# Will this change to a Trainium2 kernel pass its check?

The kernel runs 3 model parts in a row (fnetl, yuan, dsdec) on the 8 cores of one Trainium2 chip. It is written with Tile and Bass and kept as a source tree under src/, which a build step joins into one file. The check builds it, runs it in the instruction-level simulator with the race detector on, and compares the outputs with a reference. The source before the change passes.

## The change

~~~diff
--- a/src/common/norms.py
+++ b/src/common/norms.py
@@ -7,18 +7,18 @@
     first = out.start_partition()
     half = k.sb["minus_half"][first : first + rows, 0:1].to_broadcast([rows, cols])
     k.nc.gpsimd.tensor_tensor(out, out, half, op=ALU.pow)
-def added_stats(k, v, parts, extra, small, eps):
-    nc = k.nc
-    rows = v.shape[0]
-    stats = small[:, 4:16].rearrange("p (c s) -> p c s", c=2)
+def chunk_stats(small):
+    return small[:, 4:16].rearrange("p (c s) -> p c s", c=2)
+def added(k, v, parts, extra, small):
     for c, part in enumerate(parts):
         cols = slice(c * CHUNK, (c + 1) * CHUNK)
-        nc.vector.tensor_tensor(v[:, cols], part, extra[:, cols], op=ALU.add)
-        nc.vector.bn_stats(stats[:, c, :], v[:, cols])
-    moments, rstd = small[:rows, 0:2], small[:rows, 2:3]
-    nc.vector.bn_aggr(moments, stats)
-    rsqrt(k, rstd, moments[:, 1:2], eps)
-    return moments[:, 0:1], rstd
+        k.nc.vector.tensor_tensor(v[:, cols], part, extra[:, cols], op=ALU.add)
+        k.nc.vector.bn_stats(chunk_stats(small)[:, c, :], v[:, cols])
+def moments(k, small, eps):
+    mean_var, rstd = small[:, 0:2], small[:, 2:3]
+    k.nc.vector.bn_aggr(mean_var, chunk_stats(small))
+    rsqrt(k, rstd, mean_var[:, 1:2], eps)
+    return mean_var[:, 0:1], rstd
 def centered_gain(nc, out, v, mean, gain):
     nc.vector.scalar_tensor_tensor(out, v, mean, gain, op0=ALU.subtract, op1=ALU.mult)
 def scaled_bias(nc, out, v, rstd, bias):
--- a/src/common/setup.py
+++ b/src/common/setup.py
@@ -3,7 +3,7 @@
 from src.common.steps import STEP
 from src.common.types import BF16, CORES, F32, P
 from src.fnetl.config import HALF, TILES
-LANDINGS = {"bulk0": 5632, "bulk1": 4608}
+LANDINGS = {"bulk0": 5120, "bulk1": 4608}
 def bufs():
     end = STEP["end"]
     return [
@@ -12,6 +12,7 @@
         Buf("land.parts", (P, CORES, thin.WIDTH), BF16, 0, end, landing=True),
         Buf("land.rows", (P, CORES, 2, thin.T), BF16, 0, end, landing=True),
         Buf("land.squares", (CORES, thin.T), F32, 0, end, landing=True),
+        Buf("gate", (1, 32), BF16, 0, end),
         Buf("zeros", (P, 512), BF16, 0, end),
         Buf("minus_half", (P, 1), F32, 0, end),
         Buf("ones", (P, P), F32, 0, end),
--- a/src/common/stream.py
+++ b/src/common/stream.py
@@ -26,6 +26,8 @@
     def __init__(self, kit, loads):
         self.kit, self.loads, self.turn = kit, list(loads), 0
         self.ring = [kit.tc.alloc_semaphore(f"stream{i}") for i in range(RING)]
+    def gate(self, arrived):
+        self.kit.nc.sync.dma_start(out=self.kit.sb["gate"][:, :], in_=arrived)
     def pump(self, step):
         kit, batch = self.kit, []
         while self.loads and self.loads[0].step <= step:
--- a/src/common/vectors.py
+++ b/src/common/vectors.py
@@ -16,7 +16,7 @@
     Row("dsdec_cos", 32, 1, 512, 32),
     Row("dsdec_sin", 32, 1, 544, 32),
 ]
-COLUMNS = [("fnetl_g_a0", 8), ("fnetl_b_a0", 8), ("fnetl_b_m0up", 4), ("yuan_g_a", 16), ("dsdec_cos", 1), ("dsdec_sin", 1)]
+COLUMNS = [("fnetl_g_a0", 8), ("fnetl_b_a0", 8), ("fnetl_b_m0up", 4), ("dsdec_cos", 1), ("dsdec_sin", 1)]
 OWN = ("yuan_g_m", "dsdec_g_a", "dsdec_g_m")
 TOTAL = sum(n for _, n in COLUMNS)
 def bufs():
--- a/src/fnetl/handover.py
+++ b/src/fnetl/handover.py
@@ -6,9 +6,7 @@
     own = slice(0, HALF)
     norm, rows = small[own, 32:33], small[own, 34:35]
     norms.mean_square(nc, k.sb["f.v2"][own, :], y[own, :], norm, D**-0.5)
-    ps = k.ps.flip(banks[:1])
-    for d in range(DK):
-        nc.tensor.transpose(ps[:, d * HALF : (d + 1) * HALF], y[own, d * P : (d + 1) * P], k.ident[own, own])
+    ps = turned(k, y[own, :].rearrange("q (p d) -> q d p", d=DK), banks[0])
     norms.rsqrt(k, rows, norm, EPS)
     nc.vector.tensor_copy(src[:].bitcast(BF16)[:, : DK * HALF], ps[:, : DK * HALF])
     diag = k.sb["f.diag"]
@@ -17,4 +15,16 @@
     nc.tensor.matmul(ps[:, :], k.sb["ones"][own, :], diag[:], start=True, stop=True)
     nc.vector.tensor_copy(src[:, DK * HALF // 2 :], ps[:, :])
     k.ex.gather(k.sb["y.in"][:], src[:], "R p n -> S p R n")
+def turned(k, rows, bank):
+    own, ps = slice(0, HALF), k.ps.flip((bank,))
+    for d in range(DK):
+        k.nc.tensor.transpose(ps[:, d * HALF : (d + 1) * HALF], rows[:, d, :], k.ident[own, own])
+    return ps
+def send_residual(k, bank):
+    rows = k.sb["f.own"]
+    ps = turned(k, k.sb["f.y"][:HALF, :].rearrange("q (d p) -> q d p", d=DK), bank)
+    view = ps[:, : DK * HALF].rearrange("p (d q) -> p d q", d=DK)
+    k.nc.vector.tensor_copy(rows[:, :DK, :], view)
+    k.nc.scalar.copy(rows[:, DK:, :], view)
+    k.ex.scatter(k.sb["y.resT"][:], rows[:], "R p (S m) t -> S p m R t")
 
--- a/src/fnetl/mlp.py
+++ b/src/fnetl/mlp.py
@@ -1,5 +1,5 @@
 from src.common.types import ACT, P
-from src.fnetl.config import BLOCK, DK, HALF, HK, TILES, TOKENS
+from src.fnetl.config import BASE, BLOCK, DK, HALF, HK, TILES, TOKENS
 def by_core(ap):
     view = ap.rearrange("p (r q) -> p r q", q=HALF)
     return view[:, :, :32].rearrange("p r (j q) -> p r j q", q=BLOCK), view[:, :, 32:]
@@ -7,7 +7,8 @@
     full = ap[:, : 16 * BLOCK].rearrange("p (j r q) -> p r j q", r=8, q=BLOCK)
     return full, ap[:, 16 * BLOCK :].rearrange("p (r q) -> p r q", r=8)
 def up(k, par, banks):
-    nc, x1T, hT, w = k.nc, k.sb["f.x1T." + par], k.sb["f.hT." + par], k.sb["f.wup"]
+    nc, hT, w = k.nc, k.sb["f.hT." + par], k.sb["f.wup"]
+    x1T = k.sb["f.x1T"][:, :, list(BASE).index(par)]
     for m in range(HK):
         ps = k.ps.next(banks)
         for d in range(DK):
--- a/src/fnetl/norm1.py
+++ b/src/fnetl/norm1.py
@@ -3,7 +3,9 @@
 from src.fnetl.config import BASE, DK, EPS, HALF, HK, ROWS
 def run(k, mixed):
     nc, v, xhat = k.nc, k.sb["f.v"], k.sb["f.xhat"]
-    mean, rstd = norms.added_stats(k, v[:], [m[:, :] for m in mixed], k.sb["f.xres"], k.sb["f.small"][:ROWS, 0:16], EPS)
+    small = k.sb["f.small"][:ROWS, 0:16]
+    norms.added(k, v[:], [m[:, :] for m in mixed], k.sb["f.xres"], small)
+    mean, rstd = norms.moments(k, small, EPS)
     half = DK // 2 * P
     for cols in (slice(0, half), slice(half, 2 * half)):
         nc.vector.tensor_scalar(xhat[:, cols], v[:, cols], mean, rstd, op0=ALU.subtract, op1=ALU.mult)
@@ -11,8 +13,7 @@
     view = ps[:, : DK * ROWS].rearrange("p (d r) -> p d r", d=DK)
     for copy, (i, base) in zip((nc.vector.tensor_copy, nc.scalar.copy), enumerate(BASE.values())):
         copy(k.sb["f.src1"][:, i], view[:, :, base : base + HALF])
-    for par in BASE:
-        send(k, par)
+    k.ex.gather(k.sb["f.x1T"][:].rearrange("p r i d t -> p r (i d t)"), flat(k.sb["f.src1"]), "R p n -> S p R n")
 def turned(k):
     xhat = k.sb["f.xhat"]
     ps = k.ps.flip((0,))
@@ -34,8 +35,8 @@
             nc.scalar.mul(w[:, d, :], w[:, d, :], gain[:, d : d + 1])
         else:
             nc.vector.tensor_scalar_mul(w[:, d, :], w[:, d, :], gain[:, d : d + 1])
-def send(k, par):
-    k.ex.gather(k.sb["f.x1T." + par][:], k.sb["f.src1"][:, list(BASE).index(par)], "R p k t -> S p R k t")
+def flat(tile):
+    return tile[:].rearrange("p i d t -> p (i d t)")
 def residual(k):
     v, res, small = k.sb["f.v"], k.sb["f.res"], k.sb["f.small"]
     mean, rstd = small[:ROWS, 0:1], small[:ROWS, 2:3]
--- a/src/fnetl/norm2.py
+++ b/src/fnetl/norm2.py
@@ -13,9 +13,15 @@
         out.append(ps[own(par), :])
     return out
 def run(k, par, parts):
+    added(k, par, parts)
+    normed(k, par)
+def added(k, par, parts):
+    rows = own(par)
+    norms.added(k, k.sb["f.v2"][rows, :], parts, k.sb["f.res"][rows, :], k.sb["f.small"][rows, 16:32])
+def normed(k, par):
     nc, rows = k.nc, own(par)
-    v, y, res, small, affine = (k.sb["f." + n] for n in ("v2", "y", "res", "small", "affine2"))
-    mean, rstd = norms.added_stats(k, v[rows, :], parts, res[rows, :], small[rows, 16:32], EPS)
+    v, y, affine = (k.sb["f." + n] for n in ("v2", "y", "affine2"))
+    mean, rstd = norms.moments(k, k.sb["f.small"][rows, 16:32], EPS)
     norms.centered_gain(nc, v[rows, :], v[rows, :], mean, affine[rows, 0, :])
     norms.scaled_bias(nc, y[rows, :], v[rows, :], rstd, affine[rows, 1, :])
 def landings(nc):
--- a/src/fnetl/plan.py
+++ b/src/fnetl/plan.py
@@ -4,7 +4,6 @@
 from src.common.stream import Load, pieces, tiles
 from src.common.types import BF16, F32, P
 from src.fnetl.config import BASE, DK, HALF, HK, ROWS, T, TI, TILES, TOKENS
-X1 = {"odd": ("land.bulk0", 0), "even": ("land.bulk0", 3072)}
 X2 = {"odd": ("land.bulk1", 0), "even": ("land.bulk0", 0)}
 def bufs():
     def b(name, shape, dtype, born, dies, on=("", 0)):
@@ -17,7 +16,7 @@
         b("aT", (P, DK, 2 * ROWS), BF16, "dft", "dft"),
         *(b(f"{n}{i}", (P, 2, 1024), BF16, "start", "dft") for n in ("cosd", "sind") for i in range(DK // 2)),
         b("gain1", (ROWS, 1024), BF16, "start", "norm1"),
-        b("affine2", (ROWS, 2, 1024), BF16, "start", "o"),
+        b("affine2", (ROWS, 2, 1024), BF16, "start", "query"),
         b("bias", (ROWS, 1024), F32, "start", "norm1"),
         b("wup", (P, DK, 512), BF16, "start", "down"),
         b("wdn", (P, HK, 1024), BF16, "start", "norm2"),
@@ -25,17 +24,18 @@
         b("xhat", (ROWS, 1024), BF16, "norm1", "norm1"),
         b("res", (ROWS, 1024), F32, "norm1", "o"),
         b("src1", (P, 2, DK, HALF), BF16, "norm1", "down"),
-        b("small", (P, 64), F32, "norm1", "o"),
+        b("small", (P, 64), F32, "norm1", "query"),
         b("bup", (P, HK), F32, "dft", "down"),
         b("shift", (P, DK), BF16, "dft", "norm1"),
-        b("v2", (ROWS, 1024), F32, "norm2", "o"),
-        b("y", (ROWS, 1024), BF16, "norm2", "gate"),
+        b("v2", (ROWS, 1024), F32, "norm2", "query"),
+        b("y", (ROWS, 1024), BF16, "norm2", "end"),
         b("over", (P, 200), F32, "norm2", "over"),
+        b("own", (P, 2 * DK, HALF), BF16, "norm2", "over"),
         b("diag", (HALF, HALF), F32, "norm2", "over"),
     ]
+    out.append(b("x1T", (P, 8, 2, DK, HALF), BF16, "start", "down", ("land.bulk0", 0)))
     for par in BASE:
         out += [
-            b("x1T." + par, (P, 8, DK, HALF), BF16, "start", "down", on=X1[par]),
             b("hT." + par, (P, HK, TOKENS), BF16, "up", "norm2"),
             b("part." + par, (P, len(TILES), 1024), BF16, "down", "att"),
             b("recv." + par, (P, len(TILES), 1024), BF16, "start", "over", on=X2[par]),
--- a/src/schedule.py
+++ b/src/schedule.py
@@ -36,15 +36,16 @@
     vectors.run(k)
 def fnet(k):
     norm1.run(k, dft.features(k))
-    k.stream.pump(STEP["norm1"])
     norm1.fold(k, 2)
     norm1.residual(k)
     prepare.masks(k)
     prepare.swap(k)
     cache.pads(k)
     cache.rotation(k)
-    k.warm(3)
+    k.warm(6)
     order.run(mlp.up(k, "odd", (0, 1, 2, 3)))
+    k.stream.gate(k.sb["f.hT.odd"][:1, 0, :32])
+    k.stream.pump(STEP["norm1"])
     order.run(mlp.down(k, "odd", (0, 1, 2, 3)))
     order.run(mlp.up(k, "even", FILL))
     norm2.run(k, "odd", norm2.sums(k, "odd", (0, 1)))
@@ -52,9 +53,10 @@
     k.filler.fill(3.5)
     handover.send(k, (2, 3))
     order.run(prepare.fold(k))
+    handover.send_residual(k, 0)
     k.filler.finish("down.even")
-    prepare.tables(k, 0)
-    k.warm(3)
+    prepare.tables(k, 1)
+    k.warm(1.5)
 def yuan(k):
     qkv.run(k)
     for j in range(3):
@@ -67,55 +69,57 @@
     k.stream.pump(STEP["att"])
     order.run(attend.bulk_softmax(k, scored))
     k.nc.scalar.preload_act_table(ACT.Silu)
-    k.warm(3)
+    k.warm(2)
     k.stream.pump(STEP["o"])
     order.run(attend.bulk_mix(k, scored, (6, 7, 4, 5)))
     k.filler.add("o.bulk", bulk_o.project(k, FILL))
-    k.filler.fill(1.5)
+    k.filler.fill(2.4)
     thin_path.attended(k, (0, 1))
-    parts = norm2.sums(k, "even", (2, 3))
+    norm2.added(k, "even", norm2.sums(k, "even", (2, 3)))
     k.filler.finish("o.bulk")
-    norm2.run(k, "even", parts)
-    norm2.store(k, "even")
     order.run(cache.turn_up_keys(k, FILL))
     thin_path.gate_up(k, (0, 1))
     k.stream.pump(STEP["mlp"])
+    k.warm(1.2)
+    thin_path.down(k, (2, 3))
     order.run(cache.turn_cache(k, 0, FILL))
-    thin_path.down(k, (2, 3))
+    thin_path.finish(k, (0, 1))
     order.run(bulk_o.attended(k, (4, 5, 6)))
-    thin_path.finish(k, (0, 1))
+    bulk_o.send(k)
 def dsdec(k):
     k.stream.pump(STEP["sum"])
     order.run(cache.turn_cache(k, 1, FILL))
     query.run(k, (0, 1, 2, 3))
+    norm2.normed(k, "even")
     k.stream.pump(STEP["query"])
     order.run(bulk_mlp.token_norms(k, (4, 5)))
     k.filler.add("gate_up", bulk_mlp.gate_up(k, FILL))
     order.run(cache.turn_cache(k, 2, FILL))
     newtoken.run(k, 3)
+    k.filler.fill(2)
     dsdec_attend.queries(k, 0)
-    k.filler.fill(2)
     scored = dsdec_attend.scores(k, 1)
     total = dsdec_attend.soften(k, *scored)
     k.filler.fill(2)
     dsdec_attend.flip(k, (0, 3))
     dsdec_attend.mix(k, total, 1)
     k.stream.pump(STEP["mix"])
-    k.filler.fill(6)
+    k.filler.fill(7)
     finish.mixed(k, (0, 2, 3))
     finish.project(k, 1)
-    k.filler.fill(6)
+    k.filler.fill(8)
     finish.attended(k, (0, 2))
-    k.filler.fill(6)
+    k.filler.fill(8)
     finish.gate_up(k, (0, 1))
     k.filler.fill(2)
     finish.down(k, (2, 3))
     k.filler.finish("gate_up")
     k.filler.add("down", bulk_mlp.down(k, FILL))
-    k.filler.fill(2)
-    norm2.store(k, "odd")
+    k.filler.fill(6)
     finish.output(k, (0, 1))
+    for par in ("odd", "even"):
+        norm2.store(k, par)
+    k.filler.finish("down")
     norm2.output(k)
-    k.filler.finish("down")
     order.run(bulk_mlp.output(k, (4, 5, 6, 7)))
 
--- a/src/yuan/bulk_o.py
+++ b/src/yuan/bulk_o.py
@@ -1,5 +1,6 @@
 from src.common.types import ACT, CORES, P
 from src.yuan.config import BULK, HEADS
+from src.yuan.thin_path import own_residual
 def project(k, banks):
     nc, mixT, wo, part = k.nc, k.sb["y.mixT"], k.sb["y.wo"], k.sb["y.partb"]
     for m in range(16):
@@ -20,7 +21,7 @@
 def attended(k, banks):
     nc, x2T, x2g, sq = k.nc, k.sb["y.x2T"], k.sb["y.x2g"], k.sb["y.sq"]
     for m in range(2):
-        ps = own_sum(k, k.sb["y.recvb"], m, banks[m], k.sb["y.resT"][:, m, :BULK])
+        ps = own_sum(k, k.sb["y.recvb"], m, banks[m], own_residual(k)[:, m, :BULK])
         gain = k.cols["yuan_g_m own"][:, m : m + 1]
         nc.vector.tensor_scalar_mul(x2g[:, m, :], ps[:, :], gain)
         nc.scalar.activation(sq[:, m, :], ps[:, :], ACT.Square)
@@ -31,7 +32,7 @@
         nc.tensor.matmul(sums[:, :], k.sb["one_bf"][:], sq[:, m, :], start=m == 0, stop=m == 1)
     nc.scalar.copy(k.sb["y.ssrow"][:], sums[:, :])
     yield 0.3
+def send(k):
     k.ex.gather(k.sb["y.ss"][:], k.sb["y.ssrow"][:], "R p t -> S (R p) t")
-    k.ex.gather(k.sb["y.xall"][:], x2g[:], "R p m t -> S p R m t")
-    yield 0
+    k.ex.gather(k.sb["y.xall"][:], k.sb["y.x2g"][:], "R p m t -> S p R m t")
 
--- a/src/yuan/plan.py
+++ b/src/yuan/plan.py
@@ -8,11 +8,13 @@
     def b(name, shape, dtype, born, dies, landing=False, on=""):
         return Buf("y." + name, shape, dtype, STEP[born], STEP[dies], landing, on)
     return [
-        b("w3", (P, DK, 3, 256), BF16, "norm1", "qkv"),
-        b("whigh", (P, DK, 3, 256), BF16, "norm1", "over"),
-        b("tmp", (P, 2, 2, 768), F32, "down", "over"),
+        b("w3", (P, 3, DK, 256), BF16, "norm1", "qkv"),
+        b("whigh", (P, 3, DK, 256), BF16, "norm1", "over"),
+        b("tmp", (P, 2, 2, 3, 256), F32, "down", "over"),
+        b("gain", (P, 2, DK), F32, "down", "over"),
         b("cs", (P, 3, 2, P), BF16, "norm1", "over"),
         b("csT", (P, 2, T), F32, "over", "qkv"),
+        b("ga", (P, 2, DK), BF16, "norm1", "over"),
         b("swap", (P, P), BF16, "norm1", "qkv"),
         b("rope", (P, 3, T), F32, "qkv", "o"),
         b("plain", (P, 2, T), BF16, "qkv", "qkv"),
@@ -40,7 +42,7 @@
         b("s", (P, HALF), BF16, "mlp", "mlp"),
         b("hid", (P, HALF), BF16, "mlp", "mlp"),
         b("hidT", (P, BLOCKS, 64), BF16, "mlp", "sum"),
-        b("resT", (P, 2, T), BF16, "qkv", "sum"),
+        b("resT", (P, 2, CORES, 40), BF16, "start", "sum", True),
         b("partb", (P, 16, BULK), BF16, "o", "sum"),
         b("partd", (P, 16, BULK), BF16, "end", "end"),
         b("recvb", (P, CORES, 2, BULK), BF16, "start", "sum", on="land.bulk1"),
@@ -65,11 +67,16 @@
         out.append(Load("y." + buf, parts, STEP[step]))
     def qkv(half):
         rows = slice(half * DK * P, (half + 1) * DK * P)
-        return lambda t, ins: [(t[:, :, i, :], tiles(ins["yuan_" + n][rows, :])) for i, n in enumerate(("w_q", "w_k", "w_v"))]
+        return lambda t, ins: [(t[:, i], by_eight(ins["yuan_" + n][rows, :])) for i, n in enumerate(("w_q", "w_k", "w_v"))]
+    def by_eight(ap):
+        return ap.rearrange("(p k) n -> p k n", k=DK)
+    def gains(t, ins):
+        return [(t[:], ins["yuan_g_a"][:].rearrange("(half p k) -> p half k", half=2, k=DK))]
     def rotary(t, ins):
         tables = [(i, ins["yuan_" + n]) for i, n in enumerate(("cos", "sin"))]
         full = [(t[:, :2, i, :64], table[: 2 * P, :].rearrange("(t p) f -> p t f", p=P)) for i, table in tables]
         return full + [(t[: T - 2 * P, 2, i, :64], table[2 * P :, :]) for i, table in tables]
+    load("ga", gains)
     load("w3", qkv(0))
     load("whigh", qkv(1))
     load("cs", rotary)
--- a/src/yuan/prepare.py
+++ b/src/yuan/prepare.py
@@ -1,15 +1,14 @@
 from src.common.types import ALU, P
 from src.yuan.config import DK, MASKED, T, TILES
 def fold(k):
-    nc, w3, high, tmp, gain = k.nc, k.sb["y.w3"], k.sb["y.whigh"], k.sb["y.tmp"], k.cols["yuan_g_a"]
+    nc, w3, high, tmp, gain = k.nc, k.sb["y.w3"], k.sb["y.whigh"], k.sb["y.tmp"], k.sb["y.gain"]
+    nc.gpsimd.tensor_copy(gain[:], k.sb["y.ga"][:])
     for d in range(DK):
-        low, up = tmp[:, d % 2, 0, :], tmp[:, d % 2, 1, :]
-        nc.scalar.mul(low, flat(w3[:, d]), gain[:, d : d + 1])
-        nc.scalar.mul(up, flat(high[:, d]), gain[:, DK + d : DK + d + 1])
-        nc.gpsimd.tensor_tensor(flat(w3[:, d]), low, up, op=ALU.add)
+        low, up = tmp[:, d % 2, 0], tmp[:, d % 2, 1]
+        nc.scalar.mul(low, w3[:, :, d, :], gain[:, 0, d : d + 1])
+        nc.scalar.mul(up, high[:, :, d, :], gain[:, 1, d : d + 1])
+        nc.gpsimd.tensor_tensor(w3[:, :, d, :], low, up, op=ALU.add)
         yield 0
-def flat(ap):
-    return ap.rearrange("p m n -> p (m n)")
 def tables(k, bank):
     nc, cs, csT = k.nc, k.sb["y.cs"], k.sb["y.csT"]
     for tile, n in ((slice(0, 2), P), (slice(2, 3), T - 2 * P)):
--- a/src/yuan/qkv.py
+++ b/src/yuan/qkv.py
@@ -16,7 +16,7 @@
     w3 = k.sb["y.w3"]
     ps = k.ps.take(bank, cols=T)
     for d in range(DK):
-        w = w3[:, d, column // 256, column % 256 : column % 256 + P]
+        w = w3[:, column // 256, d, column % 256 : column % 256 + P]
         k.nc.tensor.matmul(ps[:, :], w, rows(k, d), start=d == 0, stop=d == DK - 1)
     k.nc.scalar.copy(k.sb["y.plain"][:, slot, :], ps[:, :])
     return ps
@@ -32,13 +32,8 @@
     for tile, (at, n) in enumerate(TILES):
         ps = k.ps.next(banks)
         for d in range(DK):
-            k.nc.tensor.matmul(ps[:n, :256], vin[:, d, at : at + n], w3[:, d, 2, :], start=d == 0, stop=d == DK - 1)
+            k.nc.tensor.matmul(ps[:n, :256], vin[:, d, at : at + n], w3[:, 2, d, :], start=d == 0, stop=d == DK - 1)
         k.nc.scalar.copy(v[:n, tile, :], ps[:n, :256])
-def residual(k):
-    pid = k.nc.sync.partition_id()
-    src = words(k)[:, :, k.bass.ds((pid % 4) * 80, 80)].rearrange("p r (m q) -> p m r q", q=40)
-    for m in range(2):
-        k.nc.sync.dma_start(out=by_core(k.sb["y.resT"][:, m, :]), in_=src[:, m])
 def run(k):
     for d in range(DK):
         k.nc.gpsimd.tensor_copy(by_core(k.sb["y.vin"][:, d, :]), rows(k, d))
@@ -52,5 +47,4 @@
             rotated(k, *held[i - 1])
     values(k, (6, 7))
     rotated(k, *held[-1])
-    residual(k)
 
--- a/src/yuan/thin_path.py
+++ b/src/yuan/thin_path.py
@@ -10,9 +10,11 @@
             w = thin.sums_columns(wo[:, h, :], g)
             k.nc.tensor.matmul(thin.group(ps, g)[:, :], mixT[:, h, BULK:], w, start=h == 0, stop=h == HEADS - 1)
     thin.reduce(k, ps, k.sb["y.part"])
+def own_residual(k):
+    return k.sb["y.resT"][:].rearrange("p m r q -> p m (r q)")
 def attended(k, banks):
     x2 = k.sb["y.x2"]
-    k.nc.vector.tensor_tensor(x2[:], thin.own_sum(k, banks[0]), k.sb["y.resT"][:, :, BULK:], op=ALU.add)
+    k.nc.vector.tensor_tensor(x2[:], thin.own_sum(k, banks[0]), own_residual(k)[:, :, BULK:], op=ALU.add)
     thin.share(k, x2[:], k.cols["yuan_g_m own"], SHARE, banks[1])
 def gate_up(k, banks):
     sb = k.sb
~~~

## Review

The diff replaces two gathers with one, adds a scatter into y.resT, moves LANDINGS bulk0 to 5120 and adds a gate load. The question is where scatter, gather, landing, LANDINGS and the X2 placements are set across the source tree.

~~~text
$ grep -rnE 'def scatter|def gather|LANDINGS|landing|recv\.|X2\b|\.resT|by_core\(|x1T|src1' src
src/schedule.py:20:        k.out_landings = {**norm2.landings(k.nc), **bulk_mlp.landings(k.nc)}
src/schedule.py:21:        landings = k.sb.landings() + [t[:, :, :] for t in k.out_landings.values()]
src/schedule.py:24:        with exchange.opened(tc, landings) as k.ex, tc.manual_schedule():
src/common/arena.py:13:    landing: bool = False
src/common/arena.py:66:    def landings(self):
src/common/arena.py:67:        return [self.open(b.name)[:] for b in self.plan.values() if b.landing]
src/common/setup.py:6:LANDINGS = {"bulk0": 5632, "bulk1": 4608}
src/common/setup.py:12:        Buf("land.parts", (P, CORES, thin.WIDTH), BF16, 0, end, landing=True),
src/common/setup.py:13:        Buf("land.rows", (P, CORES, 2, thin.T), BF16, 0, end, landing=True),
src/common/setup.py:14:        Buf("land.squares", (CORES, thin.T), F32, 0, end, landing=True),
src/common/setup.py:18:        *(Buf(f"land.{name}", (P, n), BF16, 0, end, landing=True) for name, n in LANDINGS.items()),
src/common/exchange.py:7:    def gather(self, dst, src, pattern):
src/common/exchange.py:9:    def scatter(self, dst, src, pattern):
src/common/exchange.py:16:def opened(tc, landings):
src/common/exchange.py:17:    with tc.collective(replica_groups=ALL, sems=SEMS, shared_outs=landings) as cc:
src/fnetl/norm1.py:13:        copy(k.sb["f.src1"][:, i], view[:, :, base : base + HALF])
src/fnetl/norm1.py:38:    k.ex.gather(k.sb["f.x1T." + par][:], k.sb["f.src1"][:, list(BASE).index(par)], "R p k t -> S p R k t")
src/fnetl/norm2.py:7:    recv, out = k.sb["f.recv." + par], []
src/fnetl/norm2.py:21:def landings(nc):
src/fnetl/norm2.py:24:    k.ex.gather(k.out_landings[par][:, :, :], k.sb["f.y"][own(par), :], "R q d -> S R q d")
src/fnetl/norm2.py:28:        k.nc.sync.dma_start(out=rows[1 if par == "odd" else 0], in_=k.out_landings[par][:, :, :])
src/fnetl/mlp.py:3:def by_core(ap):
src/fnetl/mlp.py:10:    nc, x1T, hT, w = k.nc, k.sb["f.x1T." + par], k.sb["f.hT." + par], k.sb["f.wup"]
src/fnetl/mlp.py:14:            nc.tensor.matmul(ps[:, :TOKENS], w[:, d, m * P : (m + 1) * P], x1T[:, :, d, :], start=d == 0, stop=d == DK - 1)
src/fnetl/mlp.py:16:        for out, in_ in zip(by_tile(hT[:, m, :]), by_core(ps[:, :TOKENS])):
src/fnetl/mlp.py:41:def scatter(k, par, j):
src/fnetl/mlp.py:43:    part, recv = k.sb["f.part." + par], k.sb["f.recv." + par]
src/fnetl/plan.py:8:X2 = {"odd": ("land.bulk1", 0), "even": ("land.bulk0", 0)}
src/fnetl/plan.py:27:        b("src1", (P, 2, DK, HALF), BF16, "norm1", "down"),
src/fnetl/plan.py:38:            b("x1T." + par, (P, 8, DK, HALF), BF16, "start", "down", on=X1[par]),
src/fnetl/plan.py:41:            b("recv." + par, (P, len(TILES), 1024), BF16, "start", "over", on=X2[par]),
src/dsdec/plan.py:9:    def b(name, shape, dtype, born, dies, landing=False, on=""):
src/dsdec/plan.py:10:        return Buf("d." + name, shape, dtype, STEP[born], STEP[dies], landing, on)
src/yuan/bulk_mlp.py:8:def landings(nc):
src/yuan/bulk_mlp.py:62:        landing = k.out_landings[tile]
src/yuan/bulk_mlp.py:63:        k.ex.gather(landing[:, :, :], rows[:n, tile, :], "R q d -> S R q d")
src/yuan/bulk_mlp.py:64:        nc.sync.dma_start(out=k.outs[1][at : at + n, :].rearrange("q (r d) -> r q d", r=8), in_=landing[:, :, :])
src/yuan/thin_path.py:15:    k.nc.vector.tensor_tensor(x2[:], thin.own_sum(k, banks[0]), k.sb["y.resT"][:, :, BULK:], op=ALU.add)
src/yuan/plan.py:8:    def b(name, shape, dtype, born, dies, landing=False, on=""):
src/yuan/plan.py:9:        return Buf("y." + name, shape, dtype, STEP[born], STEP[dies], landing, on)
(46 lines in all)
~~~

The grep shows landings opened in src/schedule.py lines 20 to 24, exchange methods in src/common/exchange.py, and f.recv.even laid on land.bulk0; 40 of 46 lines were shown, so part of yuan was cut. How do gather, scatter and SEMS work in src/common/exchange.py, which the new residual scatter uses?

~~~text
$ cat -n src/common/exchange.py | sed -n '1,40p'
1	from contextlib import contextmanager
2	from src.common.types import ALL
3	SEMS = 40
4	class Exchange:
5	    def __init__(self, cc):
6	        self.cc, self.free = cc, list(cc.sems)
7	    def gather(self, dst, src, pattern):
8	        self.send([(dst, src)], repeat=pattern)
9	    def scatter(self, dst, src, pattern):
10	        self.send([(dst, src)], rearrange=pattern)
11	    def send(self, pairs, **pattern):
12	        arrived = self.free.pop(0)
13	        inc = sum(self.cc.remote_dma_broadcast_einops(dst, src, remote_sem=arrived, **pattern) for dst, src in pairs)
14	        self.cc.wait_inc(arrived, inc, acquire=[dst for dst, _ in pairs])
15	@contextmanager
16	def opened(tc, landings):
17	    with tc.collective(replica_groups=ALL, sems=SEMS, shared_outs=landings) as cc:
18	        yield Exchange(cc)
~~~

The grep placed the sharded feed-forward and its scatter in src/fnetl/mlp.py, whose first lines the diff changes. What are its sends, their sources and destinations, and at which points are they issued, given that f.recv.even lies on land.bulk0 with f.x1T?

~~~text
$ cat -n src/fnetl/mlp.py | sed -n '1,60p'
1	from src.common.types import ACT, P
2	from src.fnetl.config import BLOCK, DK, HALF, HK, TILES, TOKENS
3	def by_core(ap):
4	    view = ap.rearrange("p (r q) -> p r q", q=HALF)
5	    return view[:, :, :32].rearrange("p r (j q) -> p r j q", q=BLOCK), view[:, :, 32:]
6	def by_tile(ap):
7	    full = ap[:, : 16 * BLOCK].rearrange("p (j r q) -> p r j q", r=8, q=BLOCK)
8	    return full, ap[:, 16 * BLOCK :].rearrange("p (r q) -> p r q", r=8)
9	def up(k, par, banks):
10	    nc, x1T, hT, w = k.nc, k.sb["f.x1T." + par], k.sb["f.hT." + par], k.sb["f.wup"]
11	    for m in range(HK):
12	        ps = k.ps.next(banks)
13	        for d in range(DK):
14	            nc.tensor.matmul(ps[:, :TOKENS], w[:, d, m * P : (m + 1) * P], x1T[:, :, d, :], start=d == 0, stop=d == DK - 1)
15	        bias = k.sb["f.bup"][:, m : m + 1]
16	        for out, in_ in zip(by_tile(hT[:, m, :]), by_core(ps[:, :TOKENS])):
17	            nc.scalar.activation(out, in_, ACT.Gelu_apprx_tanh, bias=bias)
18	        yield 1.1
19	def down(k, par, banks, send=True):
20	    nc, hT, w, part = k.nc, k.sb["f.hT." + par], k.sb["f.wdn"], k.sb["f.part." + par]
21	    held = []
22	    for j, (first, n) in enumerate(TILES):
23	        rows = 8 * n
24	        for h in range(2):
25	            ps = k.ps.next(banks)
26	            for m in range(HK):
27	                lhsT = hT[:, m, 8 * first : 8 * first + rows]
28	                nc.tensor.matmul(ps[:rows, :], lhsT, w[:, m, h * 512 : (h + 1) * 512], start=m == 0, stop=m == HK - 1)
29	            held.append((part[:rows, j, h * 512 : (h + 1) * 512], ps[:rows, :]))
30	        yield 1.8
31	        if j or send:
32	            yield from copied(k, par, held, j if send else None)
33	    yield from copied(k, par, held, None)
34	def copied(k, par, held, tile):
35	    if held:
36	        while held:
37	            k.evac(*held.pop(0))
38	        if tile is not None:
39	            scatter(k, par, tile)
40	        yield 0.01
41	def scatter(k, par, j):
42	    rows = 8 * TILES[j][1]
43	    part, recv = k.sb["f.part." + par], k.sb["f.recv." + par]
44	    k.ex.scatter(recv[:rows, j, :], part[:rows, j, :], "R (S q) n -> S (R q) n")
~~~

The same grep placed the landings in src/schedule.py, which the diff reorders. What is the order of instruction emission and step pumping around the moved calls?

~~~text
$ cat -n src/schedule.py | sed -n '10,89p'
10	from src.fnetl import plan as fnetl_plan
11	from src.yuan import attend, bulk_mlp, bulk_o, prepare, qkv, thin_path
12	from src.yuan import plan as yuan_plan
13	FILL = (4, 5, 6, 7)
14	def run(tc, ins, outs):
15	    bufs = setup.bufs() + vectors.bufs() + fnetl_plan.bufs() + yuan_plan.bufs() + dsdec_plan.bufs()
16	    loads = fnetl_plan.loads() + yuan_plan.loads() + dsdec_plan.loads()
17	    with tc.sbuf_pool(name="arena", bufs=1) as sbuf, tc.psum_pool(name="banks", bufs=1) as psum:
18	        k = Kit(tc, ins, outs, sbuf, psum, bufs, loads)
19	        k.bass, k.filler = bass, order.Filler()
20	        k.out_landings = {**norm2.landings(k.nc), **bulk_mlp.landings(k.nc)}
21	        landings = k.sb.landings() + [t[:, :, :] for t in k.out_landings.values()]
22	        dft.pads(k)
23	        k.stream.pump(STEP["start"])
24	        with exchange.opened(tc, landings) as k.ex, tc.manual_schedule():
25	            begin(k)
26	            fnet(k)
27	            yuan(k)
28	            dsdec(k)
29	def begin(k):
30	    setup.run(k)
31	    dft.tables(k)
32	    dft.own_rows(k)
33	    vectors.load_own(k)
34	    dft.positions(k)
35	    vectors.columns(k)
36	    vectors.run(k)
37	def fnet(k):
38	    norm1.run(k, dft.features(k))
39	    k.stream.pump(STEP["norm1"])
40	    norm1.fold(k, 2)
41	    norm1.residual(k)
42	    prepare.masks(k)
43	    prepare.swap(k)
44	    cache.pads(k)
45	    cache.rotation(k)
46	    k.warm(3)
47	    order.run(mlp.up(k, "odd", (0, 1, 2, 3)))
48	    order.run(mlp.down(k, "odd", (0, 1, 2, 3)))
49	    order.run(mlp.up(k, "even", FILL))
50	    norm2.run(k, "odd", norm2.sums(k, "odd", (0, 1)))
51	    k.filler.add("down.even", mlp.down(k, "even", FILL, send=False))
52	    k.filler.fill(3.5)
53	    handover.send(k, (2, 3))
54	    order.run(prepare.fold(k))
55	    k.filler.finish("down.even")
56	    prepare.tables(k, 0)
57	    k.warm(3)
58	def yuan(k):
59	    qkv.run(k)
60	    for j in range(3):
61	        mlp.scatter(k, "even", j)
62	    k.stream.pump(STEP["qkv"])
63	    attend.last_scores(k, 0)
64	    scored = attend.bulk_scores(k, (4, 5))
65	    attend.last_mix(k, (1, 2))
66	    thin_path.project(k, 3)
67	    k.stream.pump(STEP["att"])
68	    order.run(attend.bulk_softmax(k, scored))
69	    k.nc.scalar.preload_act_table(ACT.Silu)
70	    k.warm(3)
71	    k.stream.pump(STEP["o"])
72	    order.run(attend.bulk_mix(k, scored, (6, 7, 4, 5)))
73	    k.filler.add("o.bulk", bulk_o.project(k, FILL))
74	    k.filler.fill(1.5)
75	    thin_path.attended(k, (0, 1))
76	    parts = norm2.sums(k, "even", (2, 3))
77	    k.filler.finish("o.bulk")
78	    norm2.run(k, "even", parts)
79	    norm2.store(k, "even")
80	    order.run(cache.turn_up_keys(k, FILL))
81	    thin_path.gate_up(k, (0, 1))
82	    k.stream.pump(STEP["mlp"])
83	    order.run(cache.turn_cache(k, 0, FILL))
84	    thin_path.down(k, (2, 3))
85	    order.run(bulk_o.attended(k, (4, 5, 6)))
86	    thin_path.finish(k, (0, 1))
87	def dsdec(k):
88	    k.stream.pump(STEP["sum"])
89	    order.run(cache.turn_cache(k, 1, FILL))
~~~

exchange.py gives each send one semaphore from a list of 40; mlp.py lines 41 to 44 scatter part into recv, and schedule.py lines 58 to 62 issue the even scatter after qkv.run. The hazards are recv.even from byte 0 on bulk0 against x1T even readers; lifetimes of f.own, f.y and affine2; the gate on the sync queue; y.resT layout; and PSUM banks. Who lies on bulk0 and bulk1, and who sends?

~~~text
$ grep -rnE 'land\.|land\.bulk|ex\.(gather|scatter|send)|yuan_g_a|k\.cols|^(HALF|DK|T|BASE|BULK|BLOCK|TILES|RING|ROWS|TOKENS|HK|MASKED) *=' src
src/common/stream.py:2:RING = 24
src/common/setup.py:12:        Buf("land.parts", (P, CORES, thin.WIDTH), BF16, 0, end, landing=True),
src/common/setup.py:13:        Buf("land.rows", (P, CORES, 2, thin.T), BF16, 0, end, landing=True),
src/common/setup.py:14:        Buf("land.squares", (CORES, thin.T), F32, 0, end, landing=True),
src/common/setup.py:18:        *(Buf(f"land.{name}", (P, n), BF16, 0, end, landing=True) for name, n in LANDINGS.items()),
src/common/vectors.py:13:ROWS = [
src/common/vectors.py:19:COLUMNS = [("fnetl_g_a0", 8), ("fnetl_b_a0", 8), ("fnetl_b_m0up", 4), ("yuan_g_a", 16), ("dsdec_cos", 1), ("dsdec_sin", 1)]
src/common/vectors.py:58:    k.cols, at = {}, 0
src/common/vectors.py:60:        k.cols[name] = cols[:, at : at + n]
src/common/vectors.py:63:        upper = k.cols["dsdec_sin"][half * 64 + 32 : half * 64 + 64, :]
src/common/thin.py:3:T = 32
src/common/thin.py:19:    k.ex.scatter(k.sb["land.parts"][:], part[:], "R p (S c) -> S p R c")
src/common/thin.py:21:    ps, parts = k.ps.take(bank, cols=2 * T), k.sb["land.parts"]
src/common/thin.py:32:    k.ex.gather(k.sb["land.rows"][:], xg[:], "R p m t -> S p R m t")
src/common/thin.py:38:    k.ex.gather(k.sb["land.squares"][:], row[:], "R p t -> S (R p) t")
src/common/thin.py:40:    ps, squares = k.ps.take(bank, cols=2), k.sb["land.squares"]
src/fnetl/norm1.py:23:    nc, w, gain = k.nc, k.sb["f.wup"], k.cols["fnetl_g_a0"]
src/fnetl/norm1.py:26:    nc.vector.tensor_copy(shift[:], k.cols["fnetl_b_a0"])
src/fnetl/norm1.py:31:    nc.vector.tensor_tensor(bias[:], ps[:, :], k.cols["fnetl_b_m0up"], op=ALU.add)
src/fnetl/norm1.py:38:    k.ex.gather(k.sb["f.x1T." + par][:], k.sb["f.src1"][:, list(BASE).index(par)], "R p k t -> S p R k t")
src/fnetl/handover.py:19:    k.ex.gather(k.sb["y.in"][:], src[:], "R p n -> S p R n")
src/fnetl/config.py:5:DK = D // 128
src/fnetl/config.py:6:HALF = 40
src/fnetl/config.py:7:BASE = {"odd": 0, "even": 64}
src/fnetl/config.py:8:ROWS = BASE["even"] + HALF
src/fnetl/config.py:9:HK = HID // CORES // 128
src/fnetl/config.py:10:TOKENS = CORES * HALF
src/fnetl/config.py:11:BLOCK = 16
src/fnetl/config.py:12:TILES = [(0, 16), (16, 16), (32, 8)]
src/fnetl/norm2.py:24:    k.ex.gather(k.out_landings[par][:, :, :], k.sb["f.y"][own(par), :], "R q d -> S R q d")
src/fnetl/mlp.py:44:    k.ex.scatter(recv[:rows, j, :], part[:rows, j, :], "R (S q) n -> S (R q) n")
src/fnetl/plan.py:7:X1 = {"odd": ("land.bulk0", 0), "even": ("land.bulk0", 3072)}
src/fnetl/plan.py:8:X2 = {"odd": ("land.bulk1", 0), "even": ("land.bulk0", 0)}
src/dsdec/query.py:14:    thin.project(k, ps, sb["land.rows"], columns(k))
src/dsdec/query.py:19:    k.ex.scatter(sb["d.kvrow"][:], sb["d.kvn"][96 + FIRST :, :], "R (S b) n -> S b R n")
src/dsdec/query.py:30:    k.ex.scatter(sb["d.qrow"][:], qsrc[FIRST:, :, :], "R (S b) h n -> S (b R h) n")
src/dsdec/config.py:12:HALF = 342
src/dsdec/plan.py:7:ROWS = SEQS * PAD
src/dsdec/finish.py:29:    thin.share(k, x2[:], k.cols["dsdec_g_m own"], ("d.xg", "d.sqt", "d.row"), banks[1])
src/dsdec/finish.py:36:    ps = thin_mlp.gate_up(k, sb["land.rows"], weights(k), HALF, banks[0])
(62 lines in all)
~~~

The earlier grep named src/common/arena.py for the Buf record and the landings. How does it place buffers from their born and dies steps, and are both ends inclusive?

~~~text
$ cat -n src/common/arena.py | sed -n '1,80p'
1	import math
2	from dataclasses import dataclass
3	from concourse import mybir
4	SBUF_BYTES = 212_800
5	ALIGN = 64
6	@dataclass
7	class Buf:
8	    name: str
9	    shape: tuple
10	    dtype: object
11	    born: int
12	    dies: int
13	    landing: bool = False
14	    on: str = ""
15	    at: int = 0
16	    offset: int = -1
17	    @property
18	    def bytes(self):
19	        n = mybir.dt.size(self.dtype)
20	        for d in self.shape[1:]:
21	            n *= d
22	        return -(-n // ALIGN) * ALIGN
23	def fit(bufs):
24	    placed = []
25	    for b in bufs:
26	        rivals = sorted((o for o in placed if o.born <= b.dies and b.born <= o.dies), key=lambda o: o.offset)
27	        at = 0
28	        for o in rivals:
29	            if at + b.bytes <= o.offset:
30	                break
31	            at = max(at, o.offset + o.bytes)
32	        b.offset = at
33	        placed.append(b)
34	    return max(b.offset + b.bytes for b in placed)
35	def place(bufs):
36	    own = [b for b in bufs if not b.on]
37	    size = [math.sqrt(b.bytes) * (b.dies - b.born + 2) for b in own]
38	    best, seed = SBUF_BYTES + 1, 1
39	    for attempt in range(400):
40	        keys = []
41	        for s in size:
42	            seed = seed * 1103515245 + 12345 & 0x7FFFFFFF
43	            keys.append(s * (1 + attempt / 200 * (seed / 0x7FFFFFFF - 0.5)))
44	        used = fit([b for _, b in sorted(zip(keys, own), key=lambda x: (-x[0], x[1].name))])
45	        if used <= SBUF_BYTES:
46	            return {b.name: b for b in bufs}
47	        best = min(best, used)
48	    raise AssertionError(f"the buffers do not fit: {best} bytes at best")
49	class Arena:
50	    def __init__(self, pool, bufs):
51	        self.pool, self.plan, self.live = pool, place(bufs), {}
52	    def open(self, name):
53	        if name not in self.live:
54	            b = self.plan[name]
55	            self.live[name] = self.view(b) if b.on else self.pool.tile(list(b.shape), b.dtype, name=name, tag=name, offset=b.offset)
56	        return self.live[name]
57	    def view(self, b):
58	        base, n = self.open(b.on), 1
59	        for d in b.shape[1:]:
60	            n *= d
61	        flat = base[: b.shape[0], b.at : b.at + n]
62	        names = [f"d{i}" for i in range(1, len(b.shape))]
63	        sizes = dict(zip(names[1:], b.shape[2:]))
64	        return flat.rearrange(f"p ({' '.join(names)}) -> p {' '.join(names)}", **sizes)
65	    __getitem__ = open
66	    def landings(self):
67	        return [self.open(b.name)[:] for b in self.plan.values() if b.landing]
~~~

The diff deletes residual from src/yuan/qkv.py and removes its by_core use for y.resT. In which token order does by_core place tokens, and which engine first reads the gathered y.in before the even scatter?

~~~text
$ cat -n src/yuan/qkv.py | sed -n '1,58p'
1	from src.common.types import ALU, BF16, P
2	from src.yuan.config import DK, HEADS, T, TILES
3	def words(k):
4	    return k.sb["y.in"][:].bitcast(BF16)
5	def rows(k, d):
6	    return words(k)[:, :, d * 40 : (d + 1) * 40]
7	def by_core(ap):
8	    return ap.rearrange("p (r q) -> p r q", q=40)
9	def tables(k):
10	    csT, rope = k.sb["y.csT"], k.sb["y.rope"]
11	    norms = k.sb["y.in"][:, :, DK * 20 :]
12	    for i in range(2):
13	        k.nc.vector.tensor_tensor(by_core(rope[:, i, :]), by_core(csT[:, i, :]), norms, op=ALU.mult)
14	    k.nc.gpsimd.tensor_copy(by_core(rope[:, 2, :]), norms)
15	def plain(k, column, bank, slot):
16	    w3 = k.sb["y.w3"]
17	    ps = k.ps.take(bank, cols=T)
18	    for d in range(DK):
19	        w = w3[:, d, column // 256, column % 256 : column % 256 + P]
20	        k.nc.tensor.matmul(ps[:, :], w, rows(k, d), start=d == 0, stop=d == DK - 1)
21	    k.nc.scalar.copy(k.sb["y.plain"][:, slot, :], ps[:, :])
22	    return ps
23	def rotated(k, ps, bank, slot, out):
24	    nc, rope, t = k.nc, k.sb["y.rope"], k.sb["y.turned"]
25	    partner = k.ps.take(bank, cols=T)
26	    nc.tensor.matmul(partner[:, :], k.sb["y.swap"][:], k.sb["y.plain"][:, slot, :], start=True, stop=True)
27	    nc.vector.tensor_tensor(t[:, slot, 0, :], ps[:, :], rope[:, 0, :], op=ALU.mult)
28	    nc.vector.tensor_tensor(t[:, slot, 1, :], partner[:, :], rope[:, 1, :], op=ALU.mult)
29	    nc.gpsimd.tensor_tensor(out, t[:, slot, 0, :], t[:, slot, 1, :], op=ALU.add)
30	def values(k, banks):
31	    w3, vin, v = k.sb["y.w3"], k.sb["y.vin"], k.sb["y.v"]
32	    for tile, (at, n) in enumerate(TILES):
33	        ps = k.ps.next(banks)
34	        for d in range(DK):
35	            k.nc.tensor.matmul(ps[:n, :256], vin[:, d, at : at + n], w3[:, d, 2, :], start=d == 0, stop=d == DK - 1)
36	        k.nc.scalar.copy(v[:n, tile, :], ps[:n, :256])
37	def residual(k):
38	    pid = k.nc.sync.partition_id()
39	    src = words(k)[:, :, k.bass.ds((pid % 4) * 80, 80)].rearrange("p r (m q) -> p m r q", q=40)
40	    for m in range(2):
41	        k.nc.sync.dma_start(out=by_core(k.sb["y.resT"][:, m, :]), in_=src[:, m])
42	def run(k):
43	    for d in range(DK):
44	        k.nc.gpsimd.tensor_copy(by_core(k.sb["y.vin"][:, d, :]), rows(k, d))
45	    tables(k)
46	    qT, kT = k.sb["y.qT"], k.sb["y.kT"]
47	    heads = [(kT, 256, 0), (kT, 256, 1), (qT, 0, 0), (qT, 0, 1)]
48	    held = []
49	    for i, (out, column, h) in enumerate(heads):
50	        held.append((plain(k, column + h * P, i, i % 2), 4 + i % 2, i % 2, out[:, h, :]))
51	        if i:
52	            rotated(k, *held[i - 1])
53	    values(k, (6, 7))
54	    rotated(k, *held[-1])
55	    residual(k)
~~~

arena.py shows inclusive born and dies ends, and qkv.py line 44 has gpsimd read y.in for vin, while its deleted residual was a sync DMA from y.in. by_core in qkv.py keeps order (r q), as y.resT (m r q) does. Recv.even now covers part of x1T. Which engine issues the send in lib/concourse?

~~~text
$ grep -rnE 'def remote_dma_broadcast_einops|def wait_inc|def collective|class .*[Cc]ollective|acquire' lib/concourse
(library or docs, not printed)
~~~

The grep pointed to kernels/custom_comms/integration.py line 7088 for collective, and to a class whose wait_inc passes the acquired buffers on as synchronizes; it did not show the issuing engine. Which methods of integration.py issue a remote DMA broadcast and a wait_inc, and do their lines name the engine?

~~~text
$ grep -rnE 'class TileCollectiveContext|def (remote_dma|wait_inc|_wait|trigger|_trigger|_emit)|synchronizes=|WAR|nc\.(gpsimd|sync)\b|trigger_engine|engine *=' lib/concourse/kernels/custom_comms/integration.py
(library or docs, not printed)
~~~

The library grep listed gpsimd among the wait_engines of several routines but did not show the lines of the tile-level send, so gpsimd there is likely, not proved. Two tails of earlier output were cut. Which yuan tiles lie on the bulk landings, what does yuan send, and which loads belong to step norm1, whose pump moves?

~~~text
$ grep -rnE 'on="|ex\.|load\("|Load\(|k\.cols|"norm1"|"query"|add\(|STEP *=|recvd|xall' src/yuan
src/yuan/bulk_mlp.py:25:    nc, x, r2, gs, hb = (k.nc, *(k.sb["y." + s] for s in ("xall", "r2", "gs", "hb")))
src/yuan/bulk_mlp.py:49:    k.ex.scatter(k.sb["y.recvd"][:], part[:], "R p (S m) t -> S p R m t")
src/yuan/bulk_mlp.py:54:        ps = own_sum(k, k.sb["y.recvd"], m, banks[m])
src/yuan/bulk_mlp.py:63:        k.ex.gather(landing[:, :, :], rows[:n, tile, :], "R q d -> S R q d")
src/yuan/thin_path.py:16:    thin.share(k, x2[:], k.cols["yuan_g_m own"], SHARE, banks[1])
src/yuan/thin_path.py:29:    thin.share(k, y1, k.cols["dsdec_g_a own"], SHARE, banks[1])
src/yuan/plan.py:8:    def b(name, shape, dtype, born, dies, landing=False, on=""):
src/yuan/plan.py:11:        b("w3", (P, DK, 3, 256), BF16, "norm1", "qkv"),
src/yuan/plan.py:12:        b("whigh", (P, DK, 3, 256), BF16, "norm1", "over"),
src/yuan/plan.py:14:        b("cs", (P, 3, 2, P), BF16, "norm1", "over"),
src/yuan/plan.py:16:        b("swap", (P, P), BF16, "norm1", "qkv"),
src/yuan/plan.py:25:        b("mask", (P, P + 64), BF16, "norm1", "o"),
src/yuan/plan.py:31:        b("wo", (P, HEADS, 2048), BF16, "norm1", "mlp"),
src/yuan/plan.py:32:        b("wgu", (P, 2 * DK, 2, 2 * HALF), BF16, "norm1", "end"),
src/yuan/plan.py:36:        b("x2", (P, 2, 32), F32, "o", "query"),
src/yuan/plan.py:37:        b("xg", (P, 2, 32), BF16, "o", "query"),
src/yuan/plan.py:38:        b("sqt", (P, 2, 32), BF16, "o", "query"),
src/yuan/plan.py:39:        b("row", (1, 32), F32, "o", "query"),
src/yuan/plan.py:46:        b("recvb", (P, CORES, 2, BULK), BF16, "start", "sum", on="land.bulk1"),
src/yuan/plan.py:48:        b("x2g", (P, 2, BULK), BF16, "sum", "query"),
src/yuan/plan.py:50:        b("ssrow", (1, BULK), F32, "sum", "query"),
src/yuan/plan.py:52:        b("xall", (P, CORES, 2, BULK), BF16, "start", "end", on="land.bulk0"),
src/yuan/plan.py:58:        b("recvd", (P, CORES, 2, BULK), BF16, "start", "end", on="land.bulk1"),
src/yuan/plan.py:64:    def load(buf, parts, step="norm1"):
src/yuan/plan.py:65:        out.append(Load("y." + buf, parts, STEP[step]))
src/yuan/plan.py:73:    load("w3", qkv(0))
src/yuan/plan.py:74:    load("whigh", qkv(1))
src/yuan/plan.py:75:    load("cs", rotary)
src/yuan/plan.py:76:    load("wo", lambda t, ins: pieces(t[:], tiles(ins["yuan_w_o"][:, :])))
src/yuan/plan.py:77:    load("wgu", lambda t, ins: gate_up_parts(t, ins["yuan_w_gate"], ins["yuan_w_up"]))
src/yuan/plan.py:78:    load("wd", lambda t, ins: down_parts(t, ins["yuan_w_down"], HALF), "qkv")
src/yuan/prepare.py:4:    nc, w3, high, tmp, gain = k.nc, k.sb["y.w3"], k.sb["y.whigh"], k.sb["y.tmp"], k.cols["yuan_g_a"]
src/yuan/bulk_o.py:11:    k.ex.scatter(k.sb["y.recvb"][:], part[:], "R p (S m) t -> S p R m t")
src/yuan/bulk_o.py:24:        gain = k.cols["yuan_g_m own"][:, m : m + 1]
src/yuan/bulk_o.py:34:    k.ex.gather(k.sb["y.ss"][:], k.sb["y.ssrow"][:], "R p t -> S (R p) t")
src/yuan/bulk_o.py:35:    k.ex.gather(k.sb["y.xall"][:], x2g[:], "R p m t -> S p R m t")
~~~

The diff raises filler amounts before finish.output and removes norm2.store ahead of it, so bulk_mlp.down may send earlier. At which point does src/yuan/bulk_mlp.py, named in schedule.py line 11, send and read the landings?

~~~text
$ cat -n src/yuan/bulk_mlp.py | sed -n '1,66p'
1	from src.common import norms
2	from src.common.thin_mlp import blocks
3	from src.common.types import ACT, ALU, BF16, P
4	from src.yuan.bulk_o import own_sum
5	from src.yuan.config import BULK, EPS, HALF, TILES
6	PARTS = [(u, b, at, n) for u in range(2) for b, (at, n) in enumerate(blocks(HALF))]
7	NORM_TILES = [(at, min(P, BULK - at)) for at in range(0, BULK, P)]
8	def landings(nc):
9	    return {tile: nc.dram_tensor(f"y_out{tile}", [8, n, 256], BF16) for tile, (_, n) in enumerate(TILES)}
10	def token_norms(k, banks):
11	    nc, r2, ss, tok, diag = k.nc, k.sb["y.r2"], k.sb["y.ss"], k.sb["y.tok"], k.sb["y.diag"]
12	    ps = k.ps.take(banks[0], cols=8)
13	    for i, (at, n) in enumerate(NORM_TILES):
14	        nc.tensor.matmul(ps[:n, i : i + 1], ss[:, at : at + n], k.sb["mean_of"][:, :1], start=True, stop=True)
15	    for i, (at, n) in enumerate(NORM_TILES):
16	        norms.rsqrt(k, tok[:n, i : i + 1], ps[:n, i : i + 1], EPS)
17	        nc.vector.tensor_scalar_mul(diag[:n, i, :n], k.ident[:n, :n], tok[:n, i : i + 1])
18	    yield 0.2
19	    ps = k.ps.take(banks[1], cols=BULK)
20	    for i, (at, n) in enumerate(NORM_TILES):
21	        nc.tensor.matmul(ps[:, at : at + n], k.sb["ones"][:n, :], diag[:n, i, :n], start=True, stop=True)
22	    nc.vector.tensor_copy(r2[:], ps[:, :])
23	    yield 0.8
24	def gate_up(k, banks):
25	    nc, x, r2, gs, hb = (k.nc, *(k.sb["y." + s] for s in ("xall", "r2", "gs", "hb")))
26	    for i, (u, b, at, n) in enumerate(PARTS):
27	        w, both, col = k.sb["y.wgu"], [], u * HALF + at
28	        for which in range(2):
29	            ps = k.ps.next(banks, cols=BULK)
30	            for kt in range(16):
31	                nc.tensor.matmul(ps[:n, :], w[:, kt, which, col : col + n], x[:, kt // 2, kt % 2, :], start=kt == 0, stop=kt == 15)
32	                if kt == 7:
33	                    yield 1.1
34	            scaled = gs[:n, i % 2, which, :]
35	            nc.vector.tensor_tensor(scaled, ps[:n, :], r2[:n, :], op=ALU.mult)
36	            both.append(scaled)
37	            yield 1.1
38	        nc.scalar.activation(both[0], both[0], ACT.Silu)
39	        nc.vector.tensor_tensor(hb[:n, i, :], both[0], both[1], op=ALU.mult)
40	def down(k, banks):
41	    nc, wd, hb, part = k.nc, k.sb["y.wd"], k.sb["y.hb"], k.sb["y.partd"]
42	    for m in range(16):
43	        ps = k.ps.next(banks, cols=BULK)
44	        for i, (u, b, at, n) in enumerate(PARTS):
45	            w = wd[:n, u, b, m * P : (m + 1) * P]
46	            nc.tensor.matmul(ps[:, :], w, hb[:n, i, :], start=i == 0, stop=i == len(PARTS) - 1)
47	        k.evac(part[:, m, :], ps[:, :])
48	        yield 0.8
49	    k.ex.scatter(k.sb["y.recvd"][:], part[:], "R p (S m) t -> S p R m t")
50	    yield 0
51	def output(k, banks):
52	    nc, y1T, rows = k.nc, k.sb["y.y1T"], k.sb["y.rows"]
53	    for m in range(2):
54	        ps = own_sum(k, k.sb["y.recvd"], m, banks[m])
55	        nc.vector.tensor_tensor(y1T[:, m, :BULK], ps[:, :], k.sb["y.x2T"][:, m, :], op=ALU.add)
56	        yield 1.0
57	    for tile, (at, n) in enumerate(TILES):
58	        ps = k.ps.flip(banks[2:], cols=256)
59	        for m in range(2):
60	            nc.tensor.transpose(ps[:n, m * P : (m + 1) * P], y1T[:, m, at : at + n], k.ident[:])
61	        k.evac(rows[:n, tile, :], ps[:n, :])
62	        landing = k.out_landings[tile]
63	        k.ex.gather(landing[:, :, :], rows[:n, tile, :], "R q d -> S R q d")
64	        nc.sync.dma_start(out=k.outs[1][at : at + n, :].rearrange("q (r d) -> r q d", r=8), in_=landing[:, :, :])
65	        yield 0.2
~~~

bulk_mlp.py line 49 scatters y.partd into y.recvd, and plan.py lines 46 and 58 lay recvb and recvd on bulk1, xall on bulk0; norm1 loads include w3, whigh, cs, wo and wgu. Still open are fractional k.warm values, the gate ahead of stream loads, and the removed yuan_g_a column. How do the lines under src/common take these?

~~~text
$ grep -rnE 'warm|range\(|round|int\(|ring|dma_start|then_inc|wait_|TOTAL|name, n|COLUMNS|def (flip|take|next|pump)|priority|batch' src/common
src/common/kit.py:11:    def warm(self, us, bank=7):
src/common/kit.py:13:        for _ in range(int(us / 0.3)):
src/common/arena.py:39:    for attempt in range(400):
src/common/arena.py:62:        names = [f"d{i}" for i in range(1, len(b.shape))]
src/common/arena.py:64:        return flat.rearrange(f"p ({' '.join(names)}) -> p {' '.join(names)}", **sizes)
src/common/banks.py:5:    def take(self, bank, cols=512, dtype=F32, rows=P, banks=1):
src/common/banks.py:10:    def ring(self, *banks):
src/common/banks.py:13:    def next(self, banks, **kw):
src/common/banks.py:14:        return self.take(self.ring(*banks), **kw)
src/common/banks.py:15:    def flip(self, banks, cols=1024, rows=P):
src/common/banks.py:16:        return self.take(self.ring(*banks), cols=cols, dtype=BF16, rows=rows)
src/common/stream.py:8:    cols = [slice(c * n // cuts, (c + 1) * n // cuts) for c in range(cuts)]
src/common/stream.py:11:    return ap.rearrange("(k p) n -> p k n", p=128)
src/common/stream.py:14:    for u in range(2):
src/common/stream.py:15:        full = w[u * half : u * half + 256, :].rearrange("(b p) n -> p b n", p=128)
src/common/stream.py:28:        self.ring = [kit.tc.alloc_semaphore(f"stream{i}") for i in range(RING)]
src/common/stream.py:29:    def pump(self, step):
src/common/stream.py:30:        kit, batch = self.kit, []
src/common/stream.py:32:            batch.append(self.loads.pop(0))
src/common/stream.py:33:        while batch:
src/common/stream.py:34:            now, batch = batch[:RING], batch[RING:]
src/common/stream.py:38:                    sem = self.ring[self.turn % RING]
src/common/stream.py:43:                        kit.nc.sync.dma_start(out=dst, in_=src).then_inc(sem, DMA)
src/common/setup.py:18:        *(Buf(f"land.{name}", (P, n), BF16, 0, end, landing=True) for name, n in LANDINGS.items()),
src/common/consts.py:9:    view = ident[:, :rows].rearrange("p (r q) -> p q r", q=period)
src/common/vectors.py:19:COLUMNS = [("fnetl_g_a0", 8), ("fnetl_b_a0", 8), ("fnetl_b_m0up", 4), ("yuan_g_a", 16), ("dsdec_cos", 1), ("dsdec_sin", 1)]
src/common/vectors.py:21:TOTAL = sum(n for _, n in COLUMNS)
src/common/vectors.py:27:        Buf("vecs", (TOTAL, P), BF16, 0, STEP["norm1"]),
src/common/vectors.py:29:        Buf("cols", (P, TOTAL + 2 * len(OWN)), F32, 0, end),
src/common/vectors.py:34:        for name, n in COLUMNS:
src/common/vectors.py:37:                dst, src = dst.rearrange("k (c p) -> k c p", p=32), src.partition_broadcast(4).unsqueeze(0)
src/common/vectors.py:39:                src = src.rearrange("(k p) -> k p", p=P)
src/common/vectors.py:44:        views = [(r, ins[r.name][:].flatten().rearrange("(k c) -> k c", c=r.cols)) for r in ROWS]
src/common/vectors.py:50:        src = k.ins[name][:].rearrange("(k p) -> k p", p=P)
src/common/vectors.py:51:        k.nc.scalar.dma_start(out=k.sb["vown"][2 * i : 2 * i + 2, :], in_=src[k.bass.ds(pid * 2, 2), :])
src/common/vectors.py:55:    nc.tensor.transpose(ps[:, :TOTAL], k.sb["vecs"][:, :], k.ident[:TOTAL, :TOTAL])
src/common/vectors.py:56:    nc.tensor.transpose(ps[:, TOTAL : TOTAL + n], k.sb["vown"][:, :], k.ident[:n, :n])
src/common/vectors.py:57:    nc.vector.tensor_copy(cols[:], ps[:, : TOTAL + n])
src/common/vectors.py:59:    for name, n in COLUMNS + [(name + " own", 2) for name in OWN]:
src/common/vectors.py:62:    for half in range(P // 64):
(58 lines in all)
~~~

The last grep answered on warm: kit.py line 13 takes int(us / 0.3), so 1.5 and 1.2 are legal. Stream loads use 24 ring semaphores; between lines 34 and 43 of pump only line 38, which picks the semaphore, was shown. Does the changed kernel pass the build, the race detector and the comparison?

## Verdict

1. The change merges two x1T gathers, permutes yuan features, sends y.resT separately, delays norm1 loads and moves stores.
2. The risk that weighs most: x1T holds 5120 elements of bulk0, and f.recv.even covers the first 3072, now including x1T.even rows. Before, x1T.even began at 3072. A sender scatters after qkv.run (schedule.py 58-62), where gpsimd reads y.in (qkv.py 44). Each peer's y.in source follows its even up matmuls on the tensor engine (schedule.py 49, 53). This orders the overwrite if gpsimd issues sends, which is likely but unread.
3. xall needs 8 x 2 x BULK on bulk0; BULK as 288 is likely. Its source follows recvb from every peer, each sent after that peer's sums (schedule.py 76, 77).
4. recvd lies on bulk1 (plan.py 58), apart from xall, so an earlier down send cannot overwrite xall.
5. y.in rows p * 8 + d match by_eight and gains; y.resT keeps natural d * P + p, doubled for eight receivers, and by_core keeps (r q).
6. Each send pops its own semaphore (exchange.py 12). One gather fewer and one scatter more leave the count equal.
7. The arena reuses bytes with inclusive steps (arena.py 26); affine2, small and v2 reach query, and normed runs before that pump. The fit in 212800 bytes stays open.
8. The gate waits for hT.odd, produced without the delayed loads as far as read. Stream semaphore reuse stays open. Passing weighs most.

Forecast: passes.

## The check

~~~text
tile_stack_fnetl_yuan_dsdec.py: 38 modules, 1634 lines
Relative error of output 0 in the simulator: 2.918e-03
Relative error of output 1 in the simulator: 5.866e-03
Relative error of output 2 in the simulator: 6.558e-03
1 passed
~~~

## What the pass rests on

The kernel passed, so the order of the even scatter against peers' reads of x1T on bulk0 held. Its place after qkv.run, which reads every peer's y.in, looks decisive. Does the check fail when each even tile is instead scattered by mlp.down as soon as it is copied, with destinations unchanged?

The even scatters stand after qkv.run, whose gpsimd copies read y.in from all peers. A peer's y.in source follows its even up matmuls on the tensor engine, so a sender knows that x1T on land.bulk0 has been read. With send=True in mlp.down and the later loop removed, a sender has waited for the x1T gather and the odd partial sums, whose sends stand before the even up matmuls in the schedule. Its write into recv.even then has no order with a peer's reads of x1T, and the race detector should report it.

~~~diff
--- a/src/schedule.py
+++ b/src/schedule.py
@@ -49,7 +49,7 @@
     order.run(mlp.down(k, "odd", (0, 1, 2, 3)))
     order.run(mlp.up(k, "even", FILL))
     norm2.run(k, "odd", norm2.sums(k, "odd", (0, 1)))
-    k.filler.add("down.even", mlp.down(k, "even", FILL, send=False))
+    k.filler.add("down.even", mlp.down(k, "even", FILL, send=True))
     k.filler.fill(3.5)
     handover.send(k, (2, 3))
     order.run(prepare.fold(k))
@@ -59,8 +59,6 @@
     k.warm(1.5)
 def yuan(k):
     qkv.run(k)
-    for j in range(3):
-        mlp.scatter(k, "even", j)
     k.stream.pump(STEP["qkv"])
     attend.last_scores(k, 0)
     scored = attend.bulk_scores(k, (4, 5))
~~~

Likely a data race: the build should succeed, and the race detector should name a remote write into land.bulk0 (f.recv.even) against a peer's matmul read of f.x1T in mlp.up for even.

~~~text
tile_stack_fnetl_yuan_dsdec.py: 38 modules, 1632 lines
E   concourse.bass_interp.WorkerRaceCondition: Worker process crashed during simulation: 1 (exit code 1), 2 (exit code 1), 3 (exit code 1), 4 (exit code 1), 5 (exit code 1), 6 (exit code 1), 7 (exit code 1), 8 (exit code 1)
E   Worker 1 raised bass_rust.RaceCondition: Multi-core race on land.bulk0_103: prior op issued by core 0, current op issued by core 4 (detected on core 0)
E   WRITE(land.bulk0_103) without proper synchronization with prior op READ(land.bulk0_103) which is core 0 PE instruction #474, but this WRITE is only synchronized with core 0 PE instructions through #424.
E   Prior Instruction I-641 :  PE Matmult out=[dt.float32@ps7_36_640_set:[[512, 128], [1, 320]]] in=[dt.bfloat16@land.bulk0_103_set+320:[[5120, 128], [640, 8], [1, 40]], dt.bfloat16@f.wup_163_set+384:[[4096, 128], [1, 128]]] start_tensor_calc=True stop_tensor_calc=False tile_size=(128, 128) tile_position=(0, 0) ldweights=False  layer=timed_kernel
E   Current Instruction I-683 :  PL RemoteDMABroadcastHostgenTriggerAnt wait:S[Activation_88]>=32 out=[dt.bfloat16@land.bulk0_103_set:[[5120, 128], [1, 1024]]] in=[dt.bfloat16@f.part.even_670_set:[[3072, 128], [1, 1024]]] contiguous_bytes=2048 remote_sem=129 remote_sem_name=collective_4_88 local_sem_update=SyncUpdate(sync_type='semaphore', id=175, ant_name='DMAHOSTGEN1_88', update_mode='sem-add-imm', update_value=16, update_reg=None) src_stride_d=4194304 src_stride_i=262144 src_stride_j=0 dst_stride_s=4194304 dst_stride_i=262144 dst_stride_j=0 dim_i=16 dim_j=1 dst_shared=False cce=0 cce_dtype=0 replica_group_size=8 port_peer_only=False  layer=timed_kernel
E   Prior READ AP: PhysicalAccessPattern(ap=[[5120, 128], [640, 8], [1, 40]], offset=320, dtype=dt.bfloat16, dynamic_ap_info=None, memref='land.bulk0_103', memsetref='land.bulk0_103_set', shape_register=None, bass_ap=None)
E   Current WRITE AP: PhysicalAccessPattern(ap=[[5120, 16], [1, 1024]], offset=327680, dtype=dt.bfloat16, dynamic_ap_info=None, memref='land.bulk0_103', memsetref='land.bulk0_103_set', shape_register=None, bass_ap=None)
E   Shadow view of prior READ:443
E   Shadow view of current WRITE:718
E   Prior Instruction Traceback:
E     File "test_sim_stack_fnetl_yuan_dsdec.py", line 1161, in test_tile_stack_fnetl_yuan_dsdec
E       _rtest()
E     File "test_sim_stack_fnetl_yuan_dsdec.py", line 867, in test_tile_stack_fnetl_yuan_dsdec
E       _ret = tile_stack_fnetl_yuan_dsdec_kernel(tc, ins, outs)
E     File "src/main.py:8, in tile_stack_fnetl_yuan_dsdec_kernel
E       schedule__run(tc, ins, outs)
E     File "src/schedule.py:26, in schedule__run
E       schedule__fnet(k)
E     File "src/schedule.py:50, in schedule__fnet
E       common_order__run(fnetl_mlp__up(k, "even", schedule__FILL))
E     File "src/common/order.py:19, in common_order__run
E       for _ in job:
E     File "src/fnetl/mlp.py:15, in fnetl_mlp__up
E       nc.tensor.matmul(ps[:, :fnetl_config__TOKENS], w[:, d, m * common_types__P : (m + 1) * common_types__P], x1T[:, :, d, :], start=d == 0, stop=d == fnetl_config__DK - 1)
E   Current Instruction Traceback:
E     File "test_sim_stack_fnetl_yuan_dsdec.py", line 1161, in test_tile_stack_fnetl_yuan_dsdec
E       _rtest()
E     File "test_sim_stack_fnetl_yuan_dsdec.py", line 867, in test_tile_stack_fnetl_yuan_dsdec
E       _ret = tile_stack_fnetl_yuan_dsdec_kernel(tc, ins, outs)
E     File "src/main.py:8, in tile_stack_fnetl_yuan_dsdec_kernel
E       schedule__run(tc, ins, outs)
E     File "src/schedule.py:26, in schedule__run
E       schedule__fnet(k)
E     File "src/schedule.py:53, in schedule__fnet
E       k.filler.fill(3.5)
E     File "src/common/order.py:11, in fill
E       us -= next(job)
E     File "src/fnetl/mlp.py:33, in fnetl_mlp__down
E       yield from fnetl_mlp__copied(k, par, held, j if send else None)
E     File "src/fnetl/mlp.py:40, in fnetl_mlp__copied
...
E       trigger = self.tc.nc.gpsimd.remote_dma_broadcast_einops(
E     File "concourse/bass.py", line 830, in remote_dma_broadcast_einops
E   (The other workers' errors are in this exception's `raised`, and on stderr.)
1 failed
~~~

## Why

In the changed kernel f.x1T fills land.bulk0 from element 0, and f.recv.even covers its first 3072 elements, now including even rows. The even scatters follow qkv.run, whose gpsimd copies read y.in; each peer's handover transposes, which feed y.in, follow its even mlp.up matmuls on the tensor engine. The passing run agrees. With the scatters moved into mlp.down, the race detector reported RaceCondition: core 4's gpsimd-issued (PL) write into land.bulk0 against core 0's even matmul read of f.x1T. That write was issued in the filler ahead of both handover.send and qkv.run, so the try does not isolate the y.in read as the needed order. Even scatters into land.bulk0 held when issued after qkv.run, and in the changed kernel the reported one raced when mlp.down issued it before handover.send.

Read before the verdict: src/common/exchange.py:1-40, src/fnetl/mlp.py:1-60, src/schedule.py:10-89, src/common/arena.py:1-80, src/yuan/qkv.py:1-58, src/yuan/bulk_mlp.py:1-66.
